# Will this change to a Trainium2 kernel pass its check?

The kernel runs 3 model parts in a row (qformer, siglip, santa) on the 8 cores of one Trainium2 chip. It is written with Tile and Bass and kept as a source tree under src/, which a build step joins into one file. The check builds it, runs it in the instruction-level simulator with the race detector on, and compares the outputs with a reference. The source before the change passes.

## The change

~~~diff
--- a/src/common/arena.py
+++ b/src/common/arena.py
@@ -22,10 +22,11 @@
             self.at[name] = (offset, size)
             offset += size
         self.size = offset
+        self.ping = nc.alloc_sbuf_tensor_at("ping", [16, 32, 16], BF16, offset=self.base + offset)
         self.banks = [nc.alloc_psum_tensor(f"bank{i}", [128, 512], F32) for i in range(8)]
     @staticmethod
     def total():
-        return sum(ZONES.values())
+        return sum(ZONES.values()) + 1024
     def place(self, name, zone, at, shape, dtype=BF16):
         start, size = self.at[zone]
         need = mybir.dt.size(dtype)
--- a/src/common/exchange.py
+++ b/src/common/exchange.py
@@ -7,6 +7,11 @@
     def __init__(self, kit, posts):
         self.kit, self.posts = kit, posts
         shared = [ap for aps in posts.values() for ap in aps]
+        tags = [k for k in posts if k in ("parts", "mix3", "parts3", "xn0")]
+        self.ping_to = kit.arena.ping
+        for tag in tags:
+            posts = {**posts, **{f"p{tag}{r}": [] for r in range(8)}}
+        shared = shared + [self.ping_to[:, :, :]]
         self.context = kit.tc.collective(replica_groups=GROUP, shared_outs=shared, sems=len(posts))
         self.cc = self.context.__enter__()
         self.slots = dict(zip(posts, self.cc.sems, strict=True))
@@ -15,6 +20,8 @@
         for kind, dst, src, pattern, sizes in sends:
             form = {kind: pattern, "sizes": sizes}
             total += self.cc.remote_dma_broadcast_einops(dst, src, remote_sem=self.slots[name], **form)
+        if name in ("parts", "mix3", "parts3", "xn0"):
+            self.ping("p" + name, self.ping_to, sends[0][2].tensor[0:16, 0:16] if name != "mix3" else sends[0][2].tensor[0:16, 0, 0:16])
         self.cc.wait_inc(self.slots[name], total, acquire=list(self.posts[name]))
     def swap(self, name, sends):
         for arm in self.kit.tc.SwitchCoreId([mybir.EngineType.Pool], n=NODE):
@@ -33,6 +40,14 @@
             arrivals = [(len(sends(o // 2)), self.route(o, rank)["dma_engine_mask"]) for o in range(rank % 2, CORES, 2)]
             total = sum(n * bin(mask).count("1") for n, mask in arrivals)
             self.cc.wait_inc(slot, total, acquire=list(self.posts[name]))
+    def ping(self, tag, dst, src):
+        for arm in self.kit.tc.SwitchCoreId([mybir.EngineType.Pool], n=NODE):
+            rank = arm.logical % CORES
+            self.cc.remote_dma(dst[:, 8 * ("pparts", "pxn0", "pmix3", "pparts3").index(tag) + rank, :], src, remote_sem=self.slots[f"{tag}{rank}"], **self.route(arm.logical, arm.logical - rank))
+            if rank == 0:
+                for r in range(CORES):
+                    n = bin(self.route(r, 0)["dma_engine_mask"]).count("1")
+                    self.cc.wait_inc(self.slots[f"{tag}{r}"], n, acquire=[dst[:, :, :]], block_collective=True)
     def to_first(self, name, sends):
         slot = self.slots[name]
         masks = {rank: self.route(rank, 0)["dma_engine_mask"] for rank in range(CORES)}
~~~

## Review

The diff adds a ping of remote copies and extra semaphores to src/common/exchange.py, and a new SBUF tensor to src/common/arena.py. The question of this read: how do route, swap and to_first use semaphores and waits, and which engine issues them?

~~~text
$ cat -n src/common/exchange.py | sed -n '1,70p'
1	from concourse import mybir
2	from concourse.libnrt import PhysicalAddress, get_dma_mask_from_physical, logical_to_physical_core_id
3	from src.common.mesh import CORES
4	GROUP = [list(range(CORES))]
5	NODE = 128
6	class Exchange:
7	    def __init__(self, kit, posts):
8	        self.kit, self.posts = kit, posts
9	        shared = [ap for aps in posts.values() for ap in aps]
10	        self.context = kit.tc.collective(replica_groups=GROUP, shared_outs=shared, sems=len(posts))
11	        self.cc = self.context.__enter__()
12	        self.slots = dict(zip(posts, self.cc.sems, strict=True))
13	    def post(self, name, sends):
14	        total = 0
15	        for kind, dst, src, pattern, sizes in sends:
16	            form = {kind: pattern, "sizes": sizes}
17	            total += self.cc.remote_dma_broadcast_einops(dst, src, remote_sem=self.slots[name], **form)
18	        self.cc.wait_inc(self.slots[name], total, acquire=list(self.posts[name]))
19	    def swap(self, name, sends):
20	        for arm in self.kit.tc.SwitchCoreId([mybir.EngineType.Pool], n=NODE):
21	            route = self.route(arm.logical, arm.logical ^ 1)
22	            for dst, src in sends:
23	                self.cc.remote_dma(dst, src, remote_sem=self.slots[name], **route)
24	            total = len(sends) * bin(route["dma_engine_mask"]).count("1")
25	        self.cc.wait_inc(self.slots[name], total, acquire=list(self.posts[name]))
26	    def to_half(self, name, sends):
27	        slot = self.slots[name]
28	        for arm in self.kit.tc.SwitchCoreId([mybir.EngineType.Pool], n=NODE):
29	            rank = arm.logical % CORES
30	            for other in range(rank % 2, CORES, 2):
31	                for dst, src in sends(rank // 2):
32	                    self.cc.remote_dma(dst, src, remote_sem=slot, **self.route(arm.logical, arm.logical - rank + other))
33	            arrivals = [(len(sends(o // 2)), self.route(o, rank)["dma_engine_mask"]) for o in range(rank % 2, CORES, 2)]
34	            total = sum(n * bin(mask).count("1") for n, mask in arrivals)
35	            self.cc.wait_inc(slot, total, acquire=list(self.posts[name]))
36	    def to_first(self, name, sends):
37	        slot = self.slots[name]
38	        masks = {rank: self.route(rank, 0)["dma_engine_mask"] for rank in range(CORES)}
39	        for arm in self.kit.tc.SwitchCoreId([mybir.EngineType.Pool], n=NODE):
40	            rank = arm.logical % CORES
41	            for dst, src in sends(rank):
42	                self.cc.remote_dma(dst, src, remote_sem=slot, **self.route(arm.logical, arm.logical - rank))
43	            if rank == 0:
44	                total = sum(len(sends(r)) * bin(masks[r]).count("1") for r in range(CORES))
45	                self.cc.wait_inc(slot, total, acquire=list(self.posts[name]))
46	    @staticmethod
47	    def route(here, there):
48	        source, target = logical_to_physical_core_id(here), logical_to_physical_core_id(there)
49	        address = PhysicalAddress.from_phys(target)
50	        mask = get_dma_mask_from_physical(source, target)
51	        return {"pid": address.pnc, "routing_id": address.rid, "dma_engine_mask": mask}
52	    def close(self):
53	        self.context.__exit__(None, None, None)
54	def gather(dst, src, pattern, **sizes):
55	    return "repeat", dst, src, pattern, sizes
56	def scatter(dst, src, pattern, **sizes):
57	    return "rearrange", dst, src, pattern, sizes
~~~

The read showed that to_first waits only on rank 0, post waits on each core, and route supplies a mask per pair. It did not name the engine of wait_inc. The diff names posts, Exchange and the tags parts, mix3, parts3 and xn0; the question is where each is made and posted, and how many Exchange objects exist.

~~~text
$ grep -rnE 'Exchange\(|\.post\(|\.swap\(|\.to_half\(|\.to_first\(|"xn0"|"mix3"|"parts3?"|Arena\(|\.total\(\)|\.close\(' src
src/schedule.py:24:    with tc.nc.sbuf_tensor("slab", [128, Arena.total()], mybir.dt.uint8):
src/schedule.py:25:        kit = Kit(tc, ins, outs, tc.nc.sbuf_base - Arena.total())
src/schedule.py:33:        wires = Exchange(kit, one.posts())
src/schedule.py:42:        wires.close()
src/schedule.py:43:        wires = Exchange(kit, two.posts(one))
src/schedule.py:49:        wires.close()
src/schedule.py:50:        wires = Exchange(kit, three.posts(two))
src/schedule.py:57:        wires.close()
src/common/kit.py:14:        self.arena = Arena(nc, slab)
src/qformer/layer.py:38:    wires.post("mix1", [gather(plan.all1_a[:, :, :], plan.mix1_a[:, :], ROWS), gather(plan.all1_b[:, :, :], plan.mix1_b[:, :], ROWS)])
src/qformer/layer.py:48:    wires.swap("keys", source.key_swap(plan))
src/qformer/layer.py:76:    wires.swap("values", source.value_swap(plan))
src/qformer/layer.py:107:    wires.to_half("mix2", to_half(plan))
src/qformer/layer.py:138:    wires.post("parts", [scatter(plan.parts[:, :], plan.part[:, :], "R (S r) n -> S (R r) n")])
src/qformer/layer.py:153:    wires.post("xn0", [gather(plan.all_xn0[:, :, :], plan.xn0[:, :], "R (t r) n -> S (R r) t n", t=2)])
src/qformer/layer.py:155:    wires.post("y0", [gather(plan.all_y0[:, :, :], plan.y0[:, :], "R (t r) n -> S (R r) t n", t=2)])
src/qformer/plan.py:75:                "parts": bf(128, c.DIM),
src/qformer/plan.py:76:                "xn0": bf(32, c.DIM),
src/qformer/plan.py:90:            "parts": [self.parts[:, :]],
src/qformer/plan.py:91:            "xn0": [self.all_xn0[:, :, :]],
src/santa/layer.py:20:    wires.post("qkv", [scatter(plan.received[:, :, :], plan.sent[:, :], "R (S b) n -> S b R n")])
src/santa/layer.py:35:    wires.post("mix", [gather(plan.all_mix[:, :, :], plan.mix[:, :], ROWS)])
src/santa/layer.py:45:    wires.to_first("y2", lambda rank: [(plan.all_y2[:, rank, :], plan.y2[:, :])])
src/siglip/layer.py:27:    wires.post("mix3", [scatter(plan.all_a[:, :, :], plan.mix_a[:, :, :], "R p S n -> S p R n"), *thin])
src/siglip/layer.py:56:    wires.post("parts3", [scatter(plan.parts[:, :], plan.part[:, :], "R (S r) n -> S (R r) n")])
src/siglip/layer.py:72:    wires.post("xn3", [gather(plan.all_xn3[:, :], plan.xn3[:, :], "R r n -> S (R r) n")])
src/siglip/layer.py:73:    wires.post("cols3", [scatter(plan.x2_cols[:, :], plan.y1_wide[:, :], "R r (S n) -> S (R r) n")])
src/siglip/layer.py:75:    wires.post("y1", [gather(plan.all_y1[:, :, :, :], plan.y1[:, :], "R (t r) n -> S t R r n", t=2)])
src/siglip/plan.py:45:            "mix3": [self.all_a[:, :, :], self.all_b[:, :]],
src/siglip/plan.py:46:            "parts3": [self.parts[:, :]],
~~~

The grep showed three Exchange objects, at lines 33, 43 and 50 of src/schedule.py, with parts and xn0 posted in src/qformer/layer.py at 138 and 153, and mix3 and parts3 in src/siglip/layer.py. Opening src/schedule.py from its Exchange lines: what lies between each wires.close() and the next Exchange, and how is the slab base computed?

~~~text
$ cat -n src/schedule.py | sed -n '1,62p'
1	from concourse import mybir
2	from concourse.bass import ds
3	from src.common.arena import Arena
4	from src.common.consts import Consts
5	from src.common.exchange import Exchange
6	from src.common.kit import Kit
7	from src.common.order import section
8	from src.common.stream import Stream, small
9	from src.qformer import layer as qformer
10	from src.qformer.loads import early_vectors, middle_vectors
11	from src.qformer.loads import late_vectors as qformer_vectors
12	from src.qformer.loads import source as qformer_source
13	from src.qformer.plan import Plan as QformerPlan
14	from src.santa import layer as santa
15	from src.santa.loads import late_vectors as santa_vectors
16	from src.santa.loads import source as santa_source
17	from src.santa.plan import Plan as SantaPlan
18	from src.santa.plan import constants as santa_constants
19	from src.siglip import layer as siglip
20	from src.siglip.loads import late_vectors as siglip_vectors
21	from src.siglip.loads import source as siglip_source
22	from src.siglip.plan import Plan as SiglipPlan
23	def run(tc, ins, outs):
24	    with tc.nc.sbuf_tensor("slab", [128, Arena.total()], mybir.dt.uint8):
25	        kit = Kit(tc, ins, outs, tc.nc.sbuf_base - Arena.total())
26	        kit.consts = Consts(kit)
27	        one = QformerPlan(kit)
28	        two = SiglipPlan(kit, one.end)
29	        three = SantaPlan(kit, two.end, two.pack)
30	        vectors = [*qformer_vectors(kit, one, two.pack), *siglip_vectors(kit, two), *santa_vectors(kit, three)]
31	        loads = [*qformer_source(kit, one), ("vec2", None, vectors), *siglip_source(kit, two), *santa_source(kit, three)]
32	        stream = Stream(kit, loads)
33	        wires = Exchange(kit, one.posts())
34	        start(kit, one, two, three)
35	        stream.batch("w_o")
36	        qformer.self_attention(kit, one, wires)
37	        qformer.source_keys(kit, one, wires)
38	        qformer.first_close(kit, one, wires, stream)
39	        qformer.cross_attention(kit, one, wires)
40	        qformer.feed_forward(kit, one, wires, stream, two.pack)
41	        qformer.hand_over(kit, one, wires, stream)
42	        wires.close()
43	        wires = Exchange(kit, two.posts(one))
44	        qformer.rows_out(kit, one, wires)
45	        siglip.attend(kit, two, wires, stream, one.all_xn0)
46	        qformer.output(kit, one)
47	        siglip.feed_forward(kit, two, wires, stream, one.all_y0)
48	        siglip.hand_over(kit, two, wires, three)
49	        wires.close()
50	        wires = Exchange(kit, three.posts(two))
51	        siglip.rows_out(kit, two, wires)
52	        santa.columns(kit, three, wires, two.all_xn3)
53	        gate = santa.attend(kit, three, wires)
54	        stream.pause(gate)
55	        siglip.output(kit, two)
56	        santa.finish(kit, three, wires, two.x2_cols)
57	        wires.close()
58	        santa.output(kit, three)
59	def start(kit, one, two, three):
60	    with section(kit, "start") as s:
61	        read = s.op("dve", (), kit.dve.memset, three.own32[:, ds(kit.half["dve"], 1)], 0.0)
62	        first, rest = early_vectors(kit, one)
~~~

The posts of the tags parts and xn0 stand at lines 138 and 153 of src/qformer/layer.py, as the grep of the tags showed. The question of this read: which tiles are sources of those posts, what is written and read around them, and what follows the last post?

~~~text
$ cat -n src/qformer/layer.py | sed -n '100,165p'
100	        s.banks([mixed[0]], 5)
101	        s.banks([mixed[1]], 6)
102	        s.banks([exps[2][1]], 0, 1, 7)
103	        s.banks([turned[1]], 2, 3)
104	        s.banks([turned[2]], 4)
105	        s.rest(plan.x1T, plan.w_cq, plan.cq_a, plan.cq_b, plan.ck_a, plan.ck_b, plan.cv, plan.cp, plan.cpT)
106	        s.rest(plan.b_cq, plan.b_cv, plan.norm_c, plan.norm_c16, *plan.soft.tensors, kit.consts.eye, kit.consts.zeros, kit.consts.spill)
107	    wires.to_half("mix2", to_half(plan))
108	def feed_forward(kit, plan, wires, stream, pack):
109	    consts = kit.consts
110	    with section(kit, "feed_forward") as s:
111	        rows = (0, 1)
112	        close.residual(s, plan, rows, plan.b_co, turned=plan.x1T)
113	        pack.turn(s, 2)
114	        sums, banks = (4, 7), (5, 6, 0, 1, 2, 3)
115	        mlp.start(s, plan, sums)
116	        warm(s, 12, 3)
117	        projected = close.project(s, plan, rows, plan.mixT2, plan.w_co)
118	        gate = s.gate(projected[0])
119	        normed = close.norm(s, plan, rows, (2, 3), projected, plan.x2T, plan.norm_c, lambda: warm(s, 14, 5))
120	        hid = [mlp.up(s, plan, pack, 0, banks[0], normed), mlp.up(s, plan, pack, 1, banks[1])]
121	        mlp.residual(s, plan, sums)
122	        for m in range(2, 6):
123	            hid.append(mlp.up(s, plan, pack, m, banks[m]))
124	            mlp.down(s, plan, m - 2, sums, hid[m - 2])
125	        mlp.down(s, plan, 4, sums, hid[4])
126	        summed = mlp.down(s, plan, 5, sums, hid[5])
127	        preload(s, kit.ACT.Exp)
128	        out = mlp.finish(s, plan, sums, summed)
129	        s.keep(out, plan.part)
130	        s.banks([out[0]], 4)
131	        s.banks([out[1]], 7)
132	        s.banks([hid[5]], 5, 6, 0, 1, 3)
133	        s.rest(plan.x1T, plan.x2T, plan.mixT2, plan.xn, plan.w_co, plan.w_up, plan.w_down, plan.hid)
134	        s.rest(plan.b_co, plan.b_down, pack.cols, plan.norm_c, *plan.stats.tensors, *consts.close, *consts.quarter)
135	        s.rest(consts.zeros, consts.spill)
136	        s.banks([hid[5]], 2)
137	    stream.batch("w_down a of siglip", gate)
138	    wires.post("parts", [scatter(plan.parts[:, :], plan.part[:, :], "R (S r) n -> S (R r) n")])
139	def hand_over(kit, plan, wires, stream):
140	    consts = kit.consts
141	    with section(kit, "fold") as s:
142	        warm(s, 10, 0)
143	        summed, rows = fold.rows(s, plan, (5, 6))
144	        gate = s.gate(summed)
145	        warm(s, 20, 1)
146	        done = fold.hand_over(s, plan, after.EPS, rows)
147	        s.keep(rows, plan.y0)
148	        s.keep([done], plan.xn0)
149	        s.banks([done], 0, 1, 5, 6)
150	        s.rest(plan.parts, plan.rows, plan.y0, plan.g_m, plan.b_m, *plan.stats.tensors[:4])
151	        s.rest(consts.fold, consts.power, consts.zeros)
152	    stream.batch("w_down b of siglip", gate)
153	    wires.post("xn0", [gather(plan.all_xn0[:, :, :], plan.xn0[:, :], "R (t r) n -> S (R r) t n", t=2)])
154	def rows_out(kit, plan, wires):
155	    wires.post("y0", [gather(plan.all_y0[:, :, :], plan.y0[:, :], "R (t r) n -> S (R r) t n", t=2)])
156	def output(kit, plan):
157	    rows = kit.outs[0][:, :].rearrange("(t p) n -> p t n", t=2)
158	    kit.sp.dma_start(rows, plan.all_y0[:, :, :])
~~~

The two reads showed the first Exchange closed at src/schedule.py line 42, right after hand_over posts xn0, and a new one opened at line 43; plan.part is the source of parts and is kept at line 129 of src/qformer/layer.py. The diff calls wait_inc with block_collective and acquire; the question is where lib/concourse defines these.

~~~text
$ grep -rnE 'block_collective|def wait_inc|def collective|class .*Collective|shared_outs|def remote_dma' lib/concourse
(library or docs, not printed)
~~~

The grep pointed to lib/concourse/tile.py lines 603 to 734 for the collective context and wait_inc, and to lib/concourse/open_sends.py line 656 for a refusal of sends. Reading the first file from line 603: on which queue does a wait run with and without block_collective, and what must hold when a context ends?

~~~text
$ cat -n lib/concourse/tile.py | sed -n '603,682p'
(library or docs, not printed)
~~~

The grep also named lib/concourse/tile.py line 727 as wait_inc and line 734 as its block_collective parameter. The question of this read: what does wait_inc do with acquire and with block_collective, and what does it record for the slot?

~~~text
$ cat -n lib/concourse/tile.py | sed -n '683,762p'
(library or docs, not printed)
~~~

The same grep pointed to lib/concourse/open_sends.py line 656, where a message asks for a wait with block_collective. The question of this read: which condition raises that message, and does it look at each core apart?

~~~text
$ cat -n lib/concourse/open_sends.py | sed -n '600,678p'
(library or docs, not printed)
~~~

Open hazards: slot supply, ping bytes, source overwrite, Pool blocking, count mixing. The question for lib/concourse/tile.py: how large is the ring, and what happens on overflow?

~~~text
$ grep -rnE 'NUM_COLLECTIVE|collective_sems|collective_ring|ring of|_COLLECTIVE_SEM|num_collective|sems (>|<|must|exceed)|sems: int|ring slots|collective_sem_ring|def remote_dma\(' lib/concourse/tile.py
(library or docs, not printed)
~~~

The diff places ping in src/common/arena.py behind the last zone and adds 1024 to total(). The question of this read: how do base, offset and place set the bytes, and is anything else placed behind the zones?

~~~text
$ cat -n src/common/arena.py | sed -n '1,60p'
1	from concourse import mybir
2	BF16, F32 = mybir.dt.bfloat16, mybir.dt.float32
3	ZONES = {
4	    "const": 5120,
5	    "vec": 23552,
6	    "act": 21760,
7	    "a0": 22528,
8	    "a1": 22528,
9	    "a2": 26880,
10	    "a3": 18432,
11	    "a4": 9216,
12	    "kv": 7168,
13	    "row": 11264,
14	    "wire": 33792,
15	    "out": 4096,
16	}
17	class Arena:
18	    def __init__(self, nc, slab):
19	        self.nc, self.base, self.at = nc, slab, {}
20	        offset = 0
21	        for name, size in ZONES.items():
22	            self.at[name] = (offset, size)
23	            offset += size
24	        self.size = offset
25	        self.banks = [nc.alloc_psum_tensor(f"bank{i}", [128, 512], F32) for i in range(8)]
26	    @staticmethod
27	    def total():
28	        return sum(ZONES.values())
29	    def place(self, name, zone, at, shape, dtype=BF16):
30	        start, size = self.at[zone]
31	        need = mybir.dt.size(dtype)
32	        for n in shape[1:]:
33	            need *= n
34	        assert at % 32 == 0 and at + need <= size, (name, zone, at, need, size)
35	        return self.nc.alloc_sbuf_tensor_at(name, list(shape), dtype, offset=self.base + start + at)
36	    def line_up(self, zone, items, at=0):
37	        placed = {}
38	        for name, (shape, dtype) in items.items():
39	            placed[name] = self.place(name, zone, at, shape, dtype)
40	            need = mybir.dt.size(dtype)
41	            for n in shape[1:]:
42	                need *= n
43	            at += (need + 31) // 32 * 32
44	        return placed
45	    def f32(self, bank):
46	        return self.banks[bank][:, :]
47	    def bf16(self, bank):
48	        return self.banks[bank][:, :].bitcast(BF16)
~~~

In lib/concourse/tile.py the last grep pointed to a check at line 2042 that limits sems to NUM_COLLECTIVE_SEM_LANES and to slot taking from line 2328. The zones sum to 206336 bytes, so ping lies at 206336 to 207360 behind all zones. The question of this grep: what are the lane count and the usable SBUF bytes per partition?

~~~text
$ grep -rnE 'NUM_COLLECTIVE_SEM_LANES *[:=]|NUM_COLLECTIVE_SEM_LANES.*[0-9]{2}|212992|208 ?\* ?1024|def sbuf_(size|top|limit)|sbuf_(size|top|limit|max)[a-z_]* *=|SBUF_[A-Z_]+ *= *' lib/concourse
(library or docs, not printed)
~~~

The earlier grep pointed to lib/concourse/tile.py line 2328 and line 2337 for the taking of ring slots. The question of this read: what does a collective do when it wants more slots than are fresh, and what is refused there?

~~~text
$ cat -n lib/concourse/tile.py | sed -n '2328,2407p'
(library or docs, not printed)
~~~

The last grep showed no number for the lane count or the SBUF limit, and the slot lines gave no overflow rule. Both stay open. The question of the check: do 22 slots in the first Exchange and 1024 more bytes fit, and does the kernel pass?

## Verdict

1. The change adds small copies from each core to core 0 for parts, xn0, mix3 and parts3, each on a slot per sender, and blocking Pool waits on core 0.
2. Bytes: the zones sum to 206336 and total() grows by 1024. The ping tensor needs 32 x 16 x 2 = 1024 bytes behind the last zone, and its index 8 x tag + rank is distinct per send. No overlap follows. The SBUF limit was not seen: open.
3. Counts: each tag and sender has its own slot, and the wait uses that sender's route mask, as to_first does (exchange.py 38-45). The join brings the other arms up to the largest announced total (tile.py 756-760). Other increments likely cannot meet these waits.
4. Sources: part and xn0 are sent without local_sem, so Tile gives the send a completion semaphore (tile.py 634-636). A later overwrite likely waits for it. The REBASE refusal concerns local_sem sends (open_sends.py 652-657).
5. Blocking, the heaviest risk: core 0 stops its Pool queue, but the token keeps its own broadcast and ping ahead of the wait. Peers execute no such wait, and what their pings need from core 0, the ready signal of the same Exchange and the data of core 0's earlier sends, is issued before the wait. layer.py 138 and 153 then schedule.py 42-43 keep this order: core 0's next ready signal is delayed, without a cycle.
6. Slots: 6 + 16 = 22 in the first Exchange. The lane count was not seen: open, likely sufficient. The estimate is a pass.

Forecast: passes.

## The check

~~~text
tile_stack_qformer_siglip_santa.py: 38 modules, 1741 lines
Relative error of output 0 in the simulator: 4.840e-03
Relative error of output 1 in the simulator: 5.903e-03
Relative error of output 2 in the simulator: 6.651e-03
1 passed
~~~

## What the pass rests on

The check passed, so the two open limits, slot supply and SBUF bytes, did not fire, though the output gives no numbers for them. The diff gives each sender a slot of its own. The question of this read: how do the ping lines name the slot on the sending and on the waiting side?

~~~text
$ cat -n src/common/exchange.py | sed -n '6,52p'
6	class Exchange:
7	    def __init__(self, kit, posts):
8	        self.kit, self.posts = kit, posts
9	        shared = [ap for aps in posts.values() for ap in aps]
10	        tags = [k for k in posts if k in ("parts", "mix3", "parts3", "xn0")]
11	        self.ping_to = kit.arena.ping
12	        for tag in tags:
13	            posts = {**posts, **{f"p{tag}{r}": [] for r in range(8)}}
14	        shared = shared + [self.ping_to[:, :, :]]
15	        self.context = kit.tc.collective(replica_groups=GROUP, shared_outs=shared, sems=len(posts))
16	        self.cc = self.context.__enter__()
17	        self.slots = dict(zip(posts, self.cc.sems, strict=True))
18	    def post(self, name, sends):
19	        total = 0
20	        for kind, dst, src, pattern, sizes in sends:
21	            form = {kind: pattern, "sizes": sizes}
22	            total += self.cc.remote_dma_broadcast_einops(dst, src, remote_sem=self.slots[name], **form)
23	        if name in ("parts", "mix3", "parts3", "xn0"):
24	            self.ping("p" + name, self.ping_to, sends[0][2].tensor[0:16, 0:16] if name != "mix3" else sends[0][2].tensor[0:16, 0, 0:16])
25	        self.cc.wait_inc(self.slots[name], total, acquire=list(self.posts[name]))
26	    def swap(self, name, sends):
27	        for arm in self.kit.tc.SwitchCoreId([mybir.EngineType.Pool], n=NODE):
28	            route = self.route(arm.logical, arm.logical ^ 1)
29	            for dst, src in sends:
30	                self.cc.remote_dma(dst, src, remote_sem=self.slots[name], **route)
31	            total = len(sends) * bin(route["dma_engine_mask"]).count("1")
32	        self.cc.wait_inc(self.slots[name], total, acquire=list(self.posts[name]))
33	    def to_half(self, name, sends):
34	        slot = self.slots[name]
35	        for arm in self.kit.tc.SwitchCoreId([mybir.EngineType.Pool], n=NODE):
36	            rank = arm.logical % CORES
37	            for other in range(rank % 2, CORES, 2):
38	                for dst, src in sends(rank // 2):
39	                    self.cc.remote_dma(dst, src, remote_sem=slot, **self.route(arm.logical, arm.logical - rank + other))
40	            arrivals = [(len(sends(o // 2)), self.route(o, rank)["dma_engine_mask"]) for o in range(rank % 2, CORES, 2)]
41	            total = sum(n * bin(mask).count("1") for n, mask in arrivals)
42	            self.cc.wait_inc(slot, total, acquire=list(self.posts[name]))
43	    def ping(self, tag, dst, src):
44	        for arm in self.kit.tc.SwitchCoreId([mybir.EngineType.Pool], n=NODE):
45	            rank = arm.logical % CORES
46	            self.cc.remote_dma(dst[:, 8 * ("pparts", "pxn0", "pmix3", "pparts3").index(tag) + rank, :], src, remote_sem=self.slots[f"{tag}{rank}"], **self.route(arm.logical, arm.logical - rank))
47	            if rank == 0:
48	                for r in range(CORES):
49	                    n = bin(self.route(r, 0)["dma_engine_mask"]).count("1")
50	                    self.cc.wait_inc(self.slots[f"{tag}{r}"], n, acquire=[dst[:, :, :]], block_collective=True)
51	    def to_first(self, name, sends):
52	        slot = self.slots[name]
~~~

The read showed that lines 46 and 50 of src/common/exchange.py both name the slot by tag and sender rank, so each executing wait is met by one sender. The question of this run: does the kernel fail when the eight senders of a tag share one slot, with the same counts and bytes?

Each ping sender raises a slot of its own, named by tag and rank at lines 46 and 50 of src/common/exchange.py, so each executing wait on core 0 has one possible sender. The patch points all eight sends and all eight waits of a tag at the slot of rank 0 and changes no total. The first seven waits then stop at partial counts that the increments of any mix of cores can meet, in an order that nothing fixes. The race detector should report SemaphoreRace on core 0.

~~~diff
--- a/src/common/exchange.py
+++ b/src/common/exchange.py
@@ -43,11 +43,11 @@
     def ping(self, tag, dst, src):
         for arm in self.kit.tc.SwitchCoreId([mybir.EngineType.Pool], n=NODE):
             rank = arm.logical % CORES
-            self.cc.remote_dma(dst[:, 8 * ("pparts", "pxn0", "pmix3", "pparts3").index(tag) + rank, :], src, remote_sem=self.slots[f"{tag}{rank}"], **self.route(arm.logical, arm.logical - rank))
+            self.cc.remote_dma(dst[:, 8 * ("pparts", "pxn0", "pmix3", "pparts3").index(tag) + rank, :], src, remote_sem=self.slots[f"{tag}0"], **self.route(arm.logical, arm.logical - rank))
             if rank == 0:
                 for r in range(CORES):
                     n = bin(self.route(r, 0)["dma_engine_mask"]).count("1")
-                    self.cc.wait_inc(self.slots[f"{tag}{r}"], n, acquire=[dst[:, :, :]], block_collective=True)
+                    self.cc.wait_inc(self.slots[f"{tag}0"], n, acquire=[dst[:, :, :]], block_collective=True)
     def to_first(self, name, sends):
         slot = self.slots[name]
         masks = {rank: self.route(rank, 0)["dma_engine_mask"] for rank in range(CORES)}
~~~

The build likely succeeds, and the run should stop with a SemaphoreRace from the race detector on worker 1, at a ping slot of the tag parts, because a partial count can be met by different senders.

~~~text
tile_stack_qformer_siglip_santa.py: 38 modules, 1741 lines
E   concourse.bass_interp.WorkerRaceCondition: Worker process crashed during simulation: 1 (exit code 1)
E   Worker 1 raised bass_rust.SemaphoreRace: core 1 (I-2650) increments semaphore 119:collective_6_88 from 16 to 32 and is ordered neither after Pool (I-2646)'s wait for it >= 16 nor after core 0 (I-2641) (incremented it to 16), which that wait counted: on hardware it may land first and be what that wait saw instead.
1 failed
~~~

## Why

In src/common/exchange.py each ping sender raises a slot of its own, named by tag and rank, and core 0's executing Pool wait on that slot asks for that sender's whole mask count. With each tag's eight sends and eight waits moved to rank 0's slot, counts and bytes unchanged, the run ended in a SemaphoreRace: core 1's increment from 16 to 32 was ordered neither after Pool's wait for 16 nor after core 0's increment that this wait counted. The runs do not isolate ping's placement, Pool's queue order or the protection of the sources. In these runs, executing waits held on slots with one sender each and failed at a partial count of a shared slot, while waits for a shared slot's full total held in the source before the change and in the passing version.

Read before the verdict: src/common/exchange.py:1-70, src/schedule.py:1-62, src/qformer/layer.py:100-165, lib/concourse/tile.py:603-682, lib/concourse/tile.py:683-762, lib/concourse/open_sends.py:600-678, src/common/arena.py:1-60, lib/concourse/tile.py:2328-2407.
